# Will this change to a Trainium2 kernel pass its check?

The kernel runs 3 model parts in a row (aimv2, helium, llama1b) on the 8 cores of one Trainium2 chip. It is written with Tile and Bass and kept as a source tree under src/, which a build step joins into one file. The check builds it, runs it in the instruction-level simulator with the race detector on, and compares the outputs with a reference. The source before the change passes.

## The change

~~~diff
--- a/src/helium/attention.py
+++ b/src/helium/attention.py
@@ -33,8 +33,8 @@
     n = attention.mix(k, number, (t + 1) * P, b.v, b.PT[s], b.at["copied", i], b.at["scaled", t])
     k.give(n, ("PT", s))
     k.act.wait(n)
-    k.give(k.act.add(k.nc.scalar.copy(b.mixs[t][:, h, :], bank[:, 0:P])), number)
-    k.act.over(bank, b.mixs[t])
-def send(k, b, t):
-    k.exchange.gather(b.mixR[t][:], b.mixs[t][:], "R p h c -> S p R h c")
+    k.give(k.act.add(k.nc.scalar.copy((b.mixsa, b.mixsb)[h][t][:], bank[:, 0:P])), number)
+    k.act.over(bank, (b.mixsa, b.mixsb)[h][t])
+def send(k, b, t, h):
+    k.exchange.gather((b.mixa, b.mixb)[h][t][:], (b.mixsa, b.mixsb)[h][t][:], "R p c -> S p R c")
 
--- a/src/helium/plan.py
+++ b/src/helium/plan.py
@@ -18,7 +18,8 @@
     **per(TILES, "zown", [P, 2, P], BF16),
     **per(TILES, "diag", [P, P], F32),
     **per(2, "qkb", [P, 3 * P], BF16),
-    **per(TILES, "mixs", [P, HEADS, P], BF16),
+    **per(TILES, "mixsa", [P, P], BF16),
+    **per(TILES, "mixsb", [P, P], BF16),
     **per(TILES, "ys", [P, OUT], BF16),
     **per(TILES, "mean", [P, 1], F32),
     **per(TILES, "r", [P, 1], F32),
@@ -34,7 +35,8 @@
 ROTARY = {"turnA": ([P, 3, P], F32), "turnB": ([P, 3, P], F32)}
 KEYS = {"turnK": ([P, P], F32)}
 RECEIVE = {
-    **per(TILES, "mixR", [P, CORES, HEADS, P], BF16),
+    **per(TILES, "mixa", [P, CORES, P], BF16),
+    **per(TILES, "mixb", [P, CORES, P], BF16),
     **per(TILES, "yN", [P, CORES, OUT], BF16),
 }
 class Plan(Places):
--- a/src/helium/project.py
+++ b/src/helium/project.py
@@ -1,7 +1,7 @@
 from src.common import matmul
 from src.common.arena import HELIUM
-from src.common.types import P, ds
-from src.helium.config import HEADS, OUT, OUT_KT
+from src.common.types import CORES, P, ds
+from src.helium.config import HEADS, OUT
 def own_columns(k, a, b, t):
     b.at["owned", t] = k.pool.add(k.nc.gpsimd.tensor_copy(b.zown[t][:], a.zR[t][:, ds(k.own_slot, 2), :]))
     k.pool.over(b.zown[t], a.zR[t])
@@ -10,11 +10,13 @@
     out = k.bank[number][:, 0:OUT]
     k.take(k.pe, number)
     k.pe.wait(b.at["owned", t])
-    matmul.accumulate(nc, out, [(b.mixR[t][:, i // HEADS, i % HEADS, :], b.wo[:, i, :]) for i in range(OUT_KT)], stop=False)
     for j in range(2):
-        inst = nc.tensor.matmul(out[:, j * P : (j + 1) * P], b.zown[t][:, j, :], k.consts.ident[:], start=False, stop=j == 1)
+        nc.tensor.matmul(out[:, j * P : (j + 1) * P], b.zown[t][:, j, :], k.consts.ident[:], start=j == 0, stop=False)
+    for h, mix in enumerate((b.mixa[t], b.mixb[t])):
+        pairs = [(mix[:, r, :], b.wo[:, HEADS * r + h, :]) for r in range(CORES)]
+        inst = matmul.accumulate(nc, out, pairs, start=False, stop=h == HEADS - 1)
     n = k.pe.add(inst)
-    k.pe.over(b.mixR[t], b.wo, b.zown[t])
+    k.pe.over(b.mixa[t], b.mixb[t], b.wo, b.zown[t])
     k.act.wait(n)
     b.at["projected", t] = k.give(k.act.add(nc.scalar.copy(b.ys[t][:], out)), number)
     k.act.over(k.bank[number], b.ys[t])
--- a/src/outputs.py
+++ b/src/outputs.py
@@ -17,7 +17,7 @@
     k.exchange.close()
 def store_last(k, a, b, c):
     sp = k.nc.sync
-    early = a.mixR + a.x1R + a.dnR + a.zR + a.yN[1:] + b.mixR + b.yN[:1] + [c.xR, c.mixR, *c.kc, c.vc, c.wo, c.wq, c.wkv, b.wo]
+    early = a.mixR + a.x1R + a.dnR + a.zR + a.yN[1:] + b.mixa + b.mixb + b.yN[:1] + [c.xR, c.mixR, *c.kc, c.vc, c.wo, c.wq, c.wkv, b.wo]
     sp.keepalive_nop([sp.lower_ap(t[:]) for t in early])
     k.exchange.store([y0(k, a, 0), y1(k, b, 1), (k.outs[2][:, :], c.yN[:]), y1(k, b, 2)])
 
--- a/src/schedule.py
+++ b/src/schedule.py
@@ -90,17 +90,17 @@
     up, turn, down, send_down, fold, send_z = a_up.products, a_up.turn, a_down.run, a_down.send, a_fold.run, a_fold.send
     sq, products, sums, roots, rounded, spread = h_norm.squares, h_qkv.products, h_norm.sums, h_norm.roots, h_qkv.rounded, h_norm.spread
     swap, values, table, rotate, own = h_qkv.swap, h_qkv.values, h_norm.table, h_qkv.rotate, h_project.own_columns
-    mix = lambda t: [(h_att.mix, b, t, 0), (h_att.mix, b, t, 1), (h_att.send, b, t)]
+    mix = lambda t, h: [(h_att.mix, b, t, h), (h_att.send, b, t, h)]
     return [
         (sq, a, b, 0, act), (h_loads.load_back, b, [a.zR[0]]), (l_loads.load_queries, c, [a.zR[0]]),
         (products, a, b, 0, 0), (rounded, b, 0, 0), (sums, b, 0), (roots, b, 0), (products, a, b, 0, 1), (swap, b, 0, 0),
         (products, a, b, 0, 2), (rounded, b, 0, 1), (rotate, b, 0, 0), (swap, b, 0, 1), (values, b, 0), (spread, b, 0), (table, b, 0), (rotate, b, 0, 1), (own, a, b, 0),
         (warm, 4, 3),
-        (scores, b, 0, 0), (scores, b, 0, 1), (exponents, b, 0, 0), (exponents, b, 0, 1), (fold, a, 2), (send_z, a, 2), (warm, 4, 3), (divide, b, 0, 0), (weights, b, 0, 0, dve), (warm, 4, 1),
-        (divide, b, 0, 1), (weights, b, 0, 1, dve), (warm, 4, 1), *mix(0),
+        (scores, b, 0, 0), (scores, b, 0, 1), (exponents, b, 0, 0), (exponents, b, 0, 1), (fold, a, 2), (send_z, a, 2), (warm, 4, 3), (divide, b, 0, 0), (weights, b, 0, 0, dve), (divide, b, 0, 1), (warm, 4, 1),
+        *mix(0, 0), (weights, b, 0, 1, dve), (warm, 4, 1), *mix(0, 1),
         (turn, a, 3), (down, a, 3, dve, act), (a_up.squares, a, 0, act), (up, a, 0, 0), keys[0], (a_up.sums, a, 0), (a_up.roots, a, 0),
         (a_up.activate, a, 0), (up, a, 0, 1), (send_down, a, 3), (a_up.multiply, a, 0), keys[1], (a_fold.rows, a, 1), (turn, a, 0), (warm, 3, 1),
-        (h_project.run, b, 0), (l_loads.load_front, c, [b.mixR[0]]), (l_loads.load_cache, c, "k", [1], [b.mixR[0]]),
+        (h_project.run, b, 0), (l_loads.load_front, c, [b.mixb[0]]), (l_loads.load_cache, c, "k", [1], [b.mixb[0]]),
         (sq, a, b, 1, dve), (l_enter.pick, b, c), (l_enter.send, c), (products, a, b, 1, 0), (rounded, b, 1, 0), (sums, b, 1), (roots, b, 1),
         (products, a, b, 1, 1), (swap, b, 1, 0), (products, a, b, 1, 2), (rounded, b, 1, 1), (rotate, b, 1, 0), (swap, b, 1, 1), (values, b, 1),
         (spread, b, 1), (table, b, 1), (rotate, b, 1, 1), (own, a, b, 1), (fold, a, 3), (send_z, a, 3), keys[2],
@@ -108,13 +108,13 @@
         (l_enter.gain, c), (l_loads.load_cache, c, "v", [0, 1], [c.xR]), (l_loads.load_back, c, [c.xR]), (exponents, b, 1, 0), (exponents, b, 1, 1),
         (l_qkv.products, c, 0), (l_enter.sums, c), (l_enter.roots, c), (l_qkv.scale_tables, c), (divide, b, 1, 0), (divide, b, 1, 1),
         (l_qkv.products, c, 1), (l_qkv.rotate, c), (weights, b, 1, 0, act), (weights, b, 1, 1, act), keys[3], (a_fold.rows, a, 2), (a_fold.rows, a, 3),
-        (l_scores.spread, c), *mix(1), (outputs.send_first, a, b), (warm, 2, 1), (l_scores.scores, c), (sq, a, b, 2, dve),
+        (l_scores.spread, c), *mix(1, 0), *mix(1, 1), (outputs.send_first, a, b), (warm, 2, 1), (l_scores.scores, c), (sq, a, b, 2, dve),
         (l_scores.exponents, c), (products, a, b, 2, 0), (sums, b, 2), (roots, b, 2), (products, a, b, 2, 1), (rounded, b, 2, 0),
         (l_scores.divide, c), (products, a, b, 2, 2), (rounded, b, 2, 1), (swap, b, 2, 0), (l_mix.turn, c), (values, b, 2),
         (l_mix.values, c), (rotate, b, 2, 0), (swap, b, 2, 1), (spread, b, 2), (table, b, 2), (rotate, b, 2, 1), (own, a, b, 2), (warm, 6, 2),
         (l_mix.lift, c), (l_mix.send, c),
         (scores, b, 2, 0), (scores, b, 2, 1), (exponents, b, 2, 0), (exponents, b, 2, 1), (down, a, 0, dve, act), (send_down, a, 0), (warm, 2, 2),
-        (divide, b, 2, 0), (divide, b, 2, 1), (weights, b, 2, 0, dve), (weights, b, 2, 1, act), *mix(2),
+        (divide, b, 2, 0), (weights, b, 2, 0, dve), (divide, b, 2, 1), *mix(2, 0), (weights, b, 2, 1, act), *mix(2, 1),
         (outputs.store_first, a, b),
         (l_project.run, b, c), (h_project.run, b, 1), (fold, a, 0), (a_fold.rows, a, 0), (warm, 3, 2), (h_project.run, b, 2),
         (outputs.send_last, a, b, c), (outputs.store_last, a, b, c),
~~~

## Review

The diff splits the tile mixR into mixa and mixb and the tile mixs into mixsa and mixsb, and it doubles the gathers per tile. This look asks which lines of src/ name these tiles, the gather call, or the exchange object.

~~~text
$ grep -rnE 'mixR|mixs|\.gather\(|exchange|mixa|mixb' src
src/aimv2/project.py:9:    matmul.accumulate(nc, out, [(p.wo[:, i, :], p.mixR[t][:, i, :]) for i in range(KT)], stop=False)
src/aimv2/project.py:11:    k.pe.over(p.wo, p.mixR[t], p.xs)
src/aimv2/project.py:18:    k.exchange.gather(p.x1R[t][:], p.x1s[t][:], "R p c -> S p R c")
src/aimv2/plan.py:34:    **per(TILES, "mixs", [P, P], BF16),
src/aimv2/plan.py:52:    **per(TILES, "mixR", [P, CORES, P], BF16),
src/aimv2/fold.py:15:    k.exchange.gather(p.zR[t - 1][:], p.ys[t][:], "R p c -> S p R c")
src/aimv2/attention.py:27:    k.give(k.act.add(k.nc.scalar.copy(p.mixs[t][:], bank[:, 0:P])), number)
src/aimv2/attention.py:28:    k.act.over(bank, p.mixs[t])
src/aimv2/attention.py:30:    k.exchange.gather(p.mixR[t][:], p.mixs[t][:], "R p c -> S p R c")
src/aimv2/mlp_down.py:22:    k.exchange.scatter(p.dnR[t][:], p.dns[t][:], "R p S c -> S p R c")
src/outputs.py:11:    k.exchange.collect([rows(a, 1), rows(a, 2), rows(a, 3), block(b, 0)])
src/outputs.py:13:    k.exchange.store([y0(k, a, 1), y0(k, a, 2), y0(k, a, 3), y1(k, b, 0)])
src/outputs.py:15:    k.exchange.gather(c.yN[:], c.ys[:], "R b c -> S b R c")
src/outputs.py:16:    k.exchange.collect([rows(a, 0), block(b, 1), block(b, 2)])
src/outputs.py:17:    k.exchange.close()
src/outputs.py:20:    early = a.mixR + a.x1R + a.dnR + a.zR + a.yN[1:] + b.mixR + b.yN[:1] + [c.xR, c.mixR, *c.kc, c.vc, c.wo, c.wq, c.wkv, b.wo]
src/outputs.py:22:    k.exchange.store([y0(k, a, 0), y1(k, b, 1), (k.outs[2][:, :], c.yN[:]), y1(k, b, 2)])
src/schedule.py:12:from src.common import arena, consts, exchange, gains
src/schedule.py:38:        with exchange.opened(tc, a.received + b.received + c.received, 32) as k.exchange, tc.manual_schedule():
src/schedule.py:103:        (h_project.run, b, 0), (l_loads.load_front, c, [b.mixR[0]]), (l_loads.load_cache, c, "k", [1], [b.mixR[0]]),
src/common/core.py:13:        self.exchange = None
src/llama1b/mix.py:55:    k.give(act.add(nc.scalar.copy(c.mixs[:], bank[:, 0 : 2 * SEQS].rearrange("p (h b) -> p h b", h=2))), BANK)
src/llama1b/mix.py:56:    act.over(bank, c.mixs)
src/llama1b/mix.py:58:    k.exchange.gather(c.mixR[:], c.mixs[:], "R p h b -> S p R h b")
src/llama1b/project.py:8:    matmul.accumulate(nc, out, [(c.mixR[:, i // 2, i % 2, :], c.wo[:, i, :]) for i in range(KT)], stop=False)
src/llama1b/project.py:10:    k.pe.over(c.mixR, c.wo, b.ys[0])
src/llama1b/plan.py:33:    "mixs": ([P, 2, SEQS], BF16),
src/llama1b/plan.py:41:RECEIVE = {"xR": ([P, CORES, 2, SEQS], BF16), "mixR": ([P, CORES, 2, SEQS], BF16), "yN": ([SEQS, CORES, OUT], BF16)}
src/llama1b/enter.py:19:    k.exchange.gather(c.xR[:], c.xs[:], "R p j c -> S p R j c")
src/helium/project.py:13:    matmul.accumulate(nc, out, [(b.mixR[t][:, i // HEADS, i % HEADS, :], b.wo[:, i, :]) for i in range(OUT_KT)], stop=False)
src/helium/project.py:17:    k.pe.over(b.mixR[t], b.wo, b.zown[t])
src/helium/plan.py:21:    **per(TILES, "mixs", [P, HEADS, P], BF16),
src/helium/plan.py:37:    **per(TILES, "mixR", [P, CORES, HEADS, P], BF16),
src/helium/attention.py:36:    k.give(k.act.add(k.nc.scalar.copy(b.mixs[t][:, h, :], bank[:, 0:P])), number)
src/helium/attention.py:37:    k.act.over(bank, b.mixs[t])
src/helium/attention.py:39:    k.exchange.gather(b.mixR[t][:], b.mixs[t][:], "R p h c -> S p R h c")
~~~

The grep listed the tiles' lines and showed exchange.opened at src/schedule.py:38 with the received lists and the argument 32, and the exchange module imported from src/common. This look asks what that module does with the argument 32, what gather issues and increments, and what a reader waits on.

~~~text
$ cat -n src/common/exchange.py | sed -n '1,80p'
1	from contextlib import contextmanager
2	from concourse import mybir
3	from concourse.libnrt import ArmIdentity
4	from concourse.replica_groups import get_dma_mask_from_physical
5	from src.common.types import CORES, EVERYONE
6	NODE = 128
7	class Exchange:
8	    def __init__(self, tc, handle):
9	        self.tc, self.cc = tc, handle
10	        self.free = list(handle.sems)
11	        self.sent, self.count, self.sources = self.free.pop(0), 0, []
12	        self.where = {arm.logical: arm.pa for arm in (ArmIdentity(i, n=NODE) for i in range(NODE))}
13	        masks = [get_dma_mask_from_physical(self.where[r].phys, self.where[0].phys) for r in range(CORES)]
14	        self.arrivals = sum(bin(mask).count("1") for mask in masks)
15	    def broadcast(self, received, sent, **pattern):
16	        sem = self.free.pop(0)
17	        inc = self.cc.remote_dma_broadcast_einops(received, sent, remote_sem=sem, local_sem=self.sent, **pattern)
18	        self.count += self.tc.nc.gpsimd.remote_dma_broadcast_local_sem_inc
19	        self.sources.append(sent)
20	        self.cc.wait_inc(sem, inc, acquire=[received])
21	    def gather(self, received, sent, pattern):
22	        self.broadcast(received, sent, repeat=pattern)
23	    def scatter(self, received, sent, pattern):
24	        self.broadcast(received, sent, rearrange=pattern)
25	    def close(self):
26	        self.cc.wait_inc(self.sent, self.count, acquire_for_writing=self.sources, block_collective=True)
27	    def arms(self, engine):
28	        for arm in self.tc.SwitchCoreId([engine], n=NODE):
29	            rank = arm.logical % CORES
30	            yield arm, rank, self.where[arm.logical - rank]
31	    def collect(self, moves):
32	        sems = [self.free.pop(0) for _ in moves]
33	        for arm, rank, root in self.arms(mybir.EngineType.Pool):
34	            mask = get_dma_mask_from_physical(arm.pa.phys, root.phys)
35	            for sem, (_, slot, sent) in zip(sems, moves):
36	                self.cc.remote_dma(slot(rank), sent, remote_sem=sem, pid=root.pnc, routing_id=root.rid, dma_engine_mask=mask)
37	            if rank == 0:
38	                for sem, (buffer, _, _) in zip(sems, moves):
39	                    self.cc.wait_inc(sem, self.arrivals, acquire=[buffer[:]])
40	    def store(self, pairs):
41	        for _, rank, _ in self.arms(mybir.EngineType.SP):
42	            if rank == 0:
43	                for dst, src in pairs:
44	                    self.tc.nc.sync.dma_start(dst, src)
45	@contextmanager
46	def opened(tc, buffers, count):
47	    with tc.collective(replica_groups=EVERYONE, shared_outs=[b[:] for b in buffers], sems=count) as handle:
48	        yield Exchange(tc, handle)
~~~

Line 11 of exchange.py pops one semaphore for sent, lines 16 and 32 pop one per broadcast and one per collected move, and none is returned there. Hazards: exhausting the 32 of src/schedule.py:38, moved SBUF bytes, engine order, and PSUM banks held longer. How does the schedule open memory and how many sends does it list?

~~~text
$ cat -n src/schedule.py | sed -n '1,80p'
1	from contextlib import ExitStack
2	from src import outputs
3	from src.aimv2 import attention as a_att
4	from src.aimv2 import fold as a_fold
5	from src.aimv2 import loads as a_loads
6	from src.aimv2 import mlp_down as a_down
7	from src.aimv2 import mlp_up as a_up
8	from src.aimv2 import norm as a_norm
9	from src.aimv2 import plan as a_plan
10	from src.aimv2 import project as a_project
11	from src.aimv2 import qkv as a_qkv
12	from src.common import arena, consts, exchange, gains
13	from src.common.core import Core
14	from src.common.play import CUT, play
15	from src.common.warm import warm
16	from src.helium import attention as h_att
17	from src.helium import loads as h_loads
18	from src.helium import norm as h_norm
19	from src.helium import plan as h_plan
20	from src.helium import project as h_project
21	from src.helium import qkv as h_qkv
22	from src.helium import weights as h_weights
23	from src.llama1b import cache as l_cache
24	from src.llama1b import enter as l_enter
25	from src.llama1b import loads as l_loads
26	from src.llama1b import mix as l_mix
27	from src.llama1b import plan as l_plan
28	from src.llama1b import project as l_project
29	from src.llama1b import qkv as l_qkv
30	from src.llama1b import scores as l_scores
31	def run(tc, ins, outs):
32	    with ExitStack() as stack:
33	        k = Core(tc, ins, outs, stack)
34	        a = a_plan.Plan(k.arena)
35	        b = h_plan.Plan(k.arena, a.receive_end)
36	        c = l_plan.Plan(k.arena, b.work_end, b.receive_end)
37	        k.gains = gains.Gains(k.arena, k.consts.end, arena.CONSTS_END)
38	        with exchange.opened(tc, a.received + b.received + c.received, 32) as k.exchange, tc.manual_schedule():
39	            play(k, "enter", enter(k, a, b, c))
40	            play(k, "aimv2", aimv2(k, a, b, c))
41	            play(k, "helium", helium(k, a, b, c))
42	def enter(k, a, b, c):
43	    dve = k.dve
44	    turn, copy, squares = a_norm.turn, a_norm.copy, a_norm.squares
45	    return [
46	        (a_loads.load_entry, a),
47	        (consts.first,), CUT,
48	        (a_loads.load_index,), (a_loads.load_mlp, a), (h_loads.load_angles, b), (h_loads.load_queries, b),
49	        (warm, 7, 4), (turn, a, 0), (copy, a, 0, dve), (squares, a, 0), (warm, 7, 3), CUT,
50	        (gains.turn, 7, 1), CUT,
51	        (turn, a, 1), (copy, a, 1, dve), (squares, a, 1), (turn, a, 2), (copy, a, 2, dve), (squares, a, 2),
52	        (turn, a, 3), (copy, a, 3, dve), (squares, a, 3), (warm, 7, 1), (a_norm.roots, a),
53	        (a_loads.load_own, a),
54	        (consts.rest,), (h_weights.constants, b), CUT,
55	    ]
56	def aimv2(k, a, b, c):
57	    act, dve = k.act, k.dve
58	    scores, exponents, weights, copy, mix, send_mix = a_att.scores, a_att.exponents, a_att.weights, a_att.copy, a_att.mix, a_att.send
59	    project, send_x1 = a_project.run, a_project.send
60	    gain = lambda lane, w, tiles: (a_up.gains, a, lane, w, tiles)
61	    scale = lambda lane, half, tiles: (h_weights.scale, b, lane, half, tiles)
62	    sq, up, sums, roots = a_up.squares, a_up.products, a_up.sums, a_up.roots
63	    activate, multiply, turn, down, send_down = a_up.activate, a_up.multiply, a_up.turn, a_down.run, a_down.send
64	    queries, keys, values = a_qkv.copy_queries, a_qkv.copy_keys, a_qkv.copy_values
65	    return [
66	        (a_qkv.gains_qk, a), (a_qkv.gains_v, a), (a_norm.diagonals, a), (a_qkv.products_qk, a),
67	        (a_qkv.products_v, a, range(6)), (queries, a, 1, 1), (keys, a), (queries, a, 2, 2),
68	        (scores, a, 1), (a_qkv.products_v, a, (6, 7)), (scores, a, 2), (scores, a, 3), (exponents, a, 1), (values, a),
69	        (queries, a, 0, 1), (scores, a, 0), (exponents, a, 2),
70	        (warm, 4, 2), (weights, a, 1), (exponents, a, 3), (warm, 5, 2), (copy, a, 1, dve), (mix, a, 1), (send_mix, a, 1),
71	        (weights, a, 2), (warm, 6, 1), (copy, a, 2, act), (exponents, a, 0), (mix, a, 2), (send_mix, a, 2),
72	        (weights, a, 3), (warm, 5, 2), (copy, a, 3, dve), (mix, a, 3), (send_mix, a, 3),
73	        (gains.turn, 4, 2), (weights, a, 0), (warm, 6, 1), (copy, a, 0, act), (warm, 4, 3),
74	        (project, a, 1), (send_x1, a, 1), gain(dve, a.wg, range(3)), (mix, a, 0),
75	        (project, a, 2), (send_x1, a, 2), gain(dve, a.wg, range(3, 8)), gain(act, a.wu, range(2)),
76	        (project, a, 3), (send_x1, a, 3), (send_mix, a, 0), (h_loads.load_front, b, [a.x1s[3]]), (l_loads.load_cache, c, "k", [0], [a.x1s[3]]), gain(dve, a.wu, range(4, 8)), gain(act, a.wu, range(2, 4)), (warm, 4, 6),
77	        (sq, a, 1, dve),
78	        (up, a, 1, 0), (sums, a, 1), (roots, a, 1), (activate, a, 1), (up, a, 1, 1), (multiply, a, 1),
79	        (turn, a, 1), (down, a, 1, dve, act), (send_down, a, 1),
80	        (sq, a, 2, dve), (up, a, 2, 0), (h_weights.twice, b), (sums, a, 2), (roots, a, 2), scale(dve, 0, range(3)), (activate, a, 2),
~~~

The diff's hunks in src/schedule.py cover lines 90 to 106 and 108 to 120, where the helium sends and the reordered weights and mix calls stand. How many sends of each kind stand there, and which calls stand between scores, weights and mix?

~~~text
$ cat -n src/schedule.py | sed -n '81,150p'
81	        (up, a, 2, 1), (sq, a, 3, act), scale(dve, 0, (3, 4)), (multiply, a, 2), (h_weights.angles, b, (4, 5)), (turn, a, 2),
82	        (project, a, 0), scale(dve, 0, (5, 6, 7)), scale(act, 1, (0,)), scale(dve, 1, (5, 6, 7)), (warm, 2, 1),
83	        (a_fold.run, a, 1), (a_fold.send, a, 1), scale(act, 1, (1, 2, 3)), (down, a, 2, act, act), (send_down, a, 2), scale(act, 1, (4,)),
84	        (h_weights.add_up, b, (0, 1, 2, 3, 5, 6, 7, 4)), (up, a, 3, 0), (sums, a, 3), (roots, a, 3), (activate, a, 3), (up, a, 3, 1), (send_x1, a, 0),
85	        (multiply, a, 3), (warm, 7, 1),
86	    ]
87	def helium(k, a, b, c):
88	    act, dve = k.act, k.dve
89	    scores, exponents, divide, weights, keys = h_att.scores, h_att.exponents, h_att.divide, h_att.weights, l_cache.steps(k, c)
90	    up, turn, down, send_down, fold, send_z = a_up.products, a_up.turn, a_down.run, a_down.send, a_fold.run, a_fold.send
91	    sq, products, sums, roots, rounded, spread = h_norm.squares, h_qkv.products, h_norm.sums, h_norm.roots, h_qkv.rounded, h_norm.spread
92	    swap, values, table, rotate, own = h_qkv.swap, h_qkv.values, h_norm.table, h_qkv.rotate, h_project.own_columns
93	    mix = lambda t: [(h_att.mix, b, t, 0), (h_att.mix, b, t, 1), (h_att.send, b, t)]
94	    return [
95	        (sq, a, b, 0, act), (h_loads.load_back, b, [a.zR[0]]), (l_loads.load_queries, c, [a.zR[0]]),
96	        (products, a, b, 0, 0), (rounded, b, 0, 0), (sums, b, 0), (roots, b, 0), (products, a, b, 0, 1), (swap, b, 0, 0),
97	        (products, a, b, 0, 2), (rounded, b, 0, 1), (rotate, b, 0, 0), (swap, b, 0, 1), (values, b, 0), (spread, b, 0), (table, b, 0), (rotate, b, 0, 1), (own, a, b, 0),
98	        (warm, 4, 3),
99	        (scores, b, 0, 0), (scores, b, 0, 1), (exponents, b, 0, 0), (exponents, b, 0, 1), (fold, a, 2), (send_z, a, 2), (warm, 4, 3), (divide, b, 0, 0), (weights, b, 0, 0, dve), (warm, 4, 1),
100	        (divide, b, 0, 1), (weights, b, 0, 1, dve), (warm, 4, 1), *mix(0),
101	        (turn, a, 3), (down, a, 3, dve, act), (a_up.squares, a, 0, act), (up, a, 0, 0), keys[0], (a_up.sums, a, 0), (a_up.roots, a, 0),
102	        (a_up.activate, a, 0), (up, a, 0, 1), (send_down, a, 3), (a_up.multiply, a, 0), keys[1], (a_fold.rows, a, 1), (turn, a, 0), (warm, 3, 1),
103	        (h_project.run, b, 0), (l_loads.load_front, c, [b.mixR[0]]), (l_loads.load_cache, c, "k", [1], [b.mixR[0]]),
104	        (sq, a, b, 1, dve), (l_enter.pick, b, c), (l_enter.send, c), (products, a, b, 1, 0), (rounded, b, 1, 0), (sums, b, 1), (roots, b, 1),
105	        (products, a, b, 1, 1), (swap, b, 1, 0), (products, a, b, 1, 2), (rounded, b, 1, 1), (rotate, b, 1, 0), (swap, b, 1, 1), (values, b, 1),
106	        (spread, b, 1), (table, b, 1), (rotate, b, 1, 1), (own, a, b, 1), (fold, a, 3), (send_z, a, 3), keys[2],
107	        (scores, b, 1, 0), (scores, b, 1, 1), (l_qkv.tables, c),
108	        (l_enter.gain, c), (l_loads.load_cache, c, "v", [0, 1], [c.xR]), (l_loads.load_back, c, [c.xR]), (exponents, b, 1, 0), (exponents, b, 1, 1),
109	        (l_qkv.products, c, 0), (l_enter.sums, c), (l_enter.roots, c), (l_qkv.scale_tables, c), (divide, b, 1, 0), (divide, b, 1, 1),
110	        (l_qkv.products, c, 1), (l_qkv.rotate, c), (weights, b, 1, 0, act), (weights, b, 1, 1, act), keys[3], (a_fold.rows, a, 2), (a_fold.rows, a, 3),
111	        (l_scores.spread, c), *mix(1), (outputs.send_first, a, b), (warm, 2, 1), (l_scores.scores, c), (sq, a, b, 2, dve),
112	        (l_scores.exponents, c), (products, a, b, 2, 0), (sums, b, 2), (roots, b, 2), (products, a, b, 2, 1), (rounded, b, 2, 0),
113	        (l_scores.divide, c), (products, a, b, 2, 2), (rounded, b, 2, 1), (swap, b, 2, 0), (l_mix.turn, c), (values, b, 2),
114	        (l_mix.values, c), (rotate, b, 2, 0), (swap, b, 2, 1), (spread, b, 2), (table, b, 2), (rotate, b, 2, 1), (own, a, b, 2), (warm, 6, 2),
115	        (l_mix.lift, c), (l_mix.send, c),
116	        (scores, b, 2, 0), (scores, b, 2, 1), (exponents, b, 2, 0), (exponents, b, 2, 1), (down, a, 0, dve, act), (send_down, a, 0), (warm, 2, 2),
117	        (divide, b, 2, 0), (divide, b, 2, 1), (weights, b, 2, 0, dve), (weights, b, 2, 1, act), *mix(2),
118	        (outputs.store_first, a, b),
119	        (l_project.run, b, c), (h_project.run, b, 1), (fold, a, 0), (a_fold.rows, a, 0), (warm, 3, 2), (h_project.run, b, 2),
120	        (outputs.send_last, a, b, c), (outputs.store_last, a, b, c),
121	    ]
~~~

The lists show sends of mix 4, x1 4, down 4, z 3 for aimv2, three for helium becoming six, one each for enter, mix and outputs of llama1b, plus seven collected moves. How does src/helium/plan.py place mixs and mixR, and does any position or offset depend on them?

~~~text
$ cat -n src/helium/plan.py | sed -n '1,70p'
1	from src.common import arena
2	from src.common.places import Places, per
3	from src.common.types import BF16, CORES, F32, P
4	from src.helium.config import COLUMNS, HEADS, KT, OUT, OUT_KT, TILES
5	WEIGHTS = {
6	    "wqkv": ([P, KT, COLUMNS], BF16),
7	    "wtwin": ([P, KT, COLUMNS], BF16),
8	    "wo": ([P, OUT_KT, OUT], BF16),
9	}
10	WORK = {
11	    "cosn": ([P, TILES, 64], BF16),
12	    "sinn": ([P, TILES, 64], BF16),
13	    "twice": ([P, 2, TILES, 64, 2], BF16),
14	    "angles": ([P, 2, TILES * P], BF16),
15	    "onesf": ([P, P], F32),
16	    "qkT": ([P, HEADS + 1, TILES * P], BF16),
17	    "v": ([P, TILES, P], BF16),
18	    **per(TILES, "zown", [P, 2, P], BF16),
19	    **per(TILES, "diag", [P, P], F32),
20	    **per(2, "qkb", [P, 3 * P], BF16),
21	    **per(TILES, "mixs", [P, HEADS, P], BF16),
22	    **per(TILES, "ys", [P, OUT], BF16),
23	    **per(TILES, "mean", [P, 1], F32),
24	    **per(TILES, "r", [P, 1], F32),
25	    **per(TILES, "rq", [P, 1], F32),
26	    **per(TILES * HEADS, "shift", [P, 1], F32),
27	    **per(TILES * HEADS, "nmax", [P, 1], F32),
28	    **per(TILES * HEADS, "rsum", [P, 1], F32),
29	    **per(TILES * HEADS, "rinv", [P, 1], F32),
30	}
31	SOFTMAX = {**per(3, "P", [P, TILES * P], BF16), **per(3, "PT", [P, TILES, P], BF16)}
32	FOURTH = {"P3": ([P, TILES * P], BF16), "PT3": ([P, TILES, P], BF16)}
33	SQUARES = per(2, "sq", [P, KT, P], BF16)
34	ROTARY = {"turnA": ([P, 3, P], F32), "turnB": ([P, 3, P], F32)}
35	KEYS = {"turnK": ([P, P], F32)}
36	RECEIVE = {
37	    **per(TILES, "mixR", [P, CORES, HEADS, P], BF16),
38	    **per(TILES, "yN", [P, CORES, OUT], BF16),
39	}
40	class Plan(Places):
41	    def __init__(self, arena_, receive_at):
42	        super().__init__(arena_, "h_")
43	        self.at = {}
44	        self.lay(WEIGHTS, arena.WEIGHTS2, arena.WEIGHTS2_END)
45	        self.work_end = self.lay({**WORK, **KEYS}, arena.WORK2, arena.WORK2_END)
46	        self.lay(ROTARY, self.lay(SOFTMAX, arena.SOFTMAX1, arena.HEADS1), arena.HEADS1)
47	        self.lay(FOURTH, arena.WEIGHTS1 + 6 * arena.K, arena.WEIGHTS1 + 8 * arena.K)
48	        self.lay(SQUARES, arena.HEADS1, arena.HIDDEN1)
49	        self.receive_end = self.receive(RECEIVE, receive_at, arena.RECEIVE_END)
~~~

The diff hunk in src/helium/plan.py hands its tables to Places. Which lines of src/ define the placing, its alignment, its limits and the ends such as CONSTS_END?

~~~text
$ grep -rnE '.*' src/common/arena.py
1:from types import SimpleNamespace
2:from src.common.types import BF16, F32, P
3:SLAB = 207 * 1024
4:BANKS = 8
5:K = 1024
6:ENTRY, ENTRY_KEYS, ENTRY_END = 0, 16 * K, 24 * K
7:WEIGHTS1, WEIGHTS1_END = 24 * K, 49 * K
8:WORK1, WORK1_END = 49 * K, 88 * K
9:SOFTMAX1 = WORK1
10:HEADS1 = WORK1 + 8 * K
11:HIDDEN1, HIDDEN1_END = WORK1 + 12 * K, WORK1 + 12 * K + 7040
12:DOWN1 = WORK1_END - 11 * K
13:WEIGHTS2, WEIGHTS2_END = 88 * K, 112 * K
14:TWIN2, TWIN2_END = WEIGHTS2 + 8 * K, WEIGHTS2 + 16 * K
15:WORK2, WORK2_END = 112 * K, 132 * K
16:CONSTS, CONSTS_END = 132 * K, 136 * K
17:RECEIVE, RECEIVE_END = 136 * K, 206 * K
18:assert RECEIVE_END <= SLAB
19:AIMV2 = SimpleNamespace(
20:    rows=(0, 1, 2, 3), q=4, k=5, v=6, table=7,
21:    scores=(0, 1, 2, 3), weights=(4, 7), mix=(5, 6), project=(7, 1, 2, 3),
22:    gate=(4, 4, 6, 4), up=(5, 5, 7, 5), hidden=(0, 1), down=((6, 7), (2, 3), (2, 3), (2, 3)),
23:    fold=(2, 6, 2, 2), out=(2, 3, 3, 3),
24:)
25:HELIUM = SimpleNamespace(
26:    norm=(1, 0), raw=((6, 7), (6, 7), (4, 5)), swapped=(4, 5, 7), scores=((6, 7), (6, 7), (4, 5)), weights=(0, 1), project=(2, 6, 7),
27:)
28:LLAMA1B = SimpleNamespace(chain=3, qkv=2, past=2, values=2, keys=(6, 7, 4, 5))
29:class Arena:
30:    def __init__(self, nc, stack):
31:        self.nc = nc
32:        self.slab = stack.enter_context(nc.sbuf_tensor("slab", [P, SLAB // 2], BF16))
33:        self.base = nc.sbuf_base - SLAB
34:        self.bank = [stack.enter_context(nc.psum_tensor(f"bank{i}", [P, 512], F32)) for i in range(BANKS)]
35:        self.used = {}
36:    def place(self, name, shape, dtype, at, end=SLAB):
37:        size = 2 if dtype == BF16 else 4
38:        for n in shape[1:]:
39:            size *= n
40:        assert at % 64 == 0 and at + size <= end, (name, at, size, end)
(50 lines in all)
~~~

src/helium/plan.py lines 45 and 49 lay WORK by sequence up to WORK2_END and receive up to RECEIVE_END; the split keeps each byte sum. Arena line 26 puts helium banks on (0, 1) for weights. In the diff's src/helium/attention.py, who takes and gives those banks and PT, and who sets copied and scaled?

~~~text
$ cat -n src/helium/attention.py | sed -n '1,60p'
1	from src.common import attention
2	from src.common.arena import HELIUM
3	from src.common.types import P
4	from src.helium.config import HEADS
5	def slot(t, h):
6	    return (t * HEADS + h) % 4
7	def scores(k, b, t, h):
8	    nc, number, i, keys = k.nc, HELIUM.scores[t][h], t * HEADS + h, (t + 1) * P
9	    bank = k.bank[number]
10	    k.take(k.pe, number)
11	    k.pe.wait(b.at["rotated", t])
12	    nc.tensor.matmul(bank[:, 0:keys], b.qkT[:, h, t * P : keys], b.qkT[:, HEADS, 0:keys], start=True, stop=False)
13	    b.at["scored", i] = k.pe.add(nc.tensor.matmul(bank[:, t * P : keys], k.consts.ident[:], k.consts.causal[:], start=False, stop=True))
14	    k.pe.over(b.qkT, bank)
15	def exponents(k, b, t, h):
16	    number, i, keys = HELIUM.scores[t][h], t * HEADS + h, (t + 1) * P
17	    k.take(k.act, ("P", slot(t, h)))
18	    scale = (b.rq[t], b.at["scale", t], b.shift[i])
19	    b.at["powered", i] = attention.exponents(k, number, keys, b.nmax[i], b.P[slot(t, h)], b.rsum[i], b.at["scored", i], scale)
20	    k.act.over(b.rq[t])
21	def divide(k, b, t, h):
22	    i = t * HEADS + h
23	    b.at["divided", i] = attention.divide(k, (t + 1) * P, b.P[slot(t, h)], b.rsum[i], b.rinv[i], b.at["powered", i])
24	def weights(k, b, t, h, lane):
25	    number, i, keys, s = HELIUM.weights[h], t * HEADS + h, (t + 1) * P, slot(t, h)
26	    n = attention.turn(k, number, keys, b.P[s], b.at.get(("divided", i)))
27	    k.give(n, ("P", s))
28	    k.take(lane, ("PT", s))
29	    b.at["copied", i] = attention.copy(k, number, keys, b.PT[s], n, lane)
30	def mix(k, b, t, h):
31	    number, i, s = HELIUM.scores[t][h], t * HEADS + h, slot(t, h)
32	    bank = k.bank[number]
33	    n = attention.mix(k, number, (t + 1) * P, b.v, b.PT[s], b.at["copied", i], b.at["scaled", t])
34	    k.give(n, ("PT", s))
35	    k.act.wait(n)
36	    k.give(k.act.add(k.nc.scalar.copy(b.mixs[t][:, h, :], bank[:, 0:P])), number)
37	    k.act.over(bank, b.mixs[t])
38	def send(k, b, t):
39	    k.exchange.gather(b.mixR[t][:], b.mixs[t][:], "R p h c -> S p R h c")
~~~

The diff's src/helium/project.py starts the sum with start on j equal to 0 alone, so columns P to 2P are first written with start False. Which lines of the docs say how far start clears PSUM, the written columns or a whole bank?

~~~text
$ grep -rnE 'start=|start flag|zero region|start_tensor|pending.?zero|accumulat.*(bank|flag|start)' docs
(library or docs, not printed)
~~~

docs/trainium-docs/memories/02-psum.md lines 124 to 129 say that on TRN2 start resets the written bits, not the data, across the bank that holds the output, in each group of 32 partitions that the matmul writes, and that a following matmul with start False replaces what lies in the bytes there that were left unwritten. The product with zown writes all 128 partitions, so columns P to 2P stay right. With 1 + 24 + 7 semaphores for 32, does the library's collective hand out all the asked ones?

~~~text
$ grep -rnE 'def (collective|wait_inc|remote_dma_broadcast_einops|keepalive_nop|remote_dma)\b|shared_outs|self\.sems|sems:|remote_dma_broadcast_local_sem_inc|len\(.*sems\)|range\(sems\)|MAX_SEM' lib/concourse
(library or docs, not printed)
~~~

That grep printed declarations in lib/concourse/bass.py and kernels but not Tile's collective limits, so that question is still open. From src/helium/plan.py's lay and receive and the diff's accumulate with start False: how do the places under src/common round an offset, and does accumulate take start?

~~~text
$ grep -rnE '\bstart\b|\b64\b|\bat\b|\.used|self\.place|\.received|def (lay|receive|per|accumulate|give|take|over|wait)\b' src/common
src/common/warm.py:5:        inst = nc.tensor.matmul(bank[:], zeros[:, 0:128], zeros[:], start=True, stop=True)
src/common/arena.py:35:        self.used = {}
src/common/arena.py:36:    def place(self, name, shape, dtype, at, end=SLAB):
src/common/arena.py:40:        assert at % 64 == 0 and at + size <= end, (name, at, size, end)
src/common/arena.py:41:        tensor = self.nc.alloc_sbuf_tensor_at(name, list(shape), dtype, offset=self.base + at)
src/common/arena.py:42:        self.used[name] = (at, at + size)
src/common/arena.py:43:        return tensor, -(-(at + size) // 64) * 64
src/common/arena.py:44:    def lay(self, places, at, end, prefix=""):
src/common/arena.py:47:            out[name], at = self.place(prefix + name, shape, dtype, at, end)
src/common/arena.py:48:        return out, at
src/common/gains.py:10:    def __init__(self, arena_, at, end):
src/common/gains.py:12:        self.first, at = arena_.place("gain_rows1", [8, P], BF16, at, end)
src/common/gains.py:13:        self.second, at = arena_.place("gain_rows2", [16, P], BF16, at, end)
src/common/gains.py:14:        self.third, self.end = arena_.place("gain_rows3", [PAIRS, 2 * P], BF16, at, end)
src/common/gains.py:31:    at = (0, rows)[which - 1]
src/common/gains.py:33:        nc.tensor.transpose(wide(bank)[:, at + n * b : at + n * (b + 1)], steps[:, b, :], ident[0:n, 0:n])
src/common/gains.py:34:    at = (n * step, 0)[which - 1]
src/common/gains.py:35:    mark = k.pe.add(nc.tensor.transpose(wide(bank)[:, at : at + rows], raw[:], ident[0:rows, 0:rows]))
src/common/core.py:15:    def take(self, lane, *names):
src/common/core.py:24:    def give(self, mark, *names):
src/common/lanes.py:24:    def wait(self, *marks):
src/common/lanes.py:31:    def over(self, *tensors):
src/common/consts.py:11:    "own_key": ([64, 16], BF16),
src/common/consts.py:45:    k.pool.add(g.affine_select(pairs[:, :, 0], pairs[:, :, 0], [[-2, 64]], ALU.is_equal, 0.0, base=-1, channel_multiplier=1))
src/common/consts.py:46:    k.pool.add(g.affine_select(pairs[:, :, 1], c.ones[:, 0:64], [[-2, 64]], ALU.is_equal, 0.0, base=0, channel_multiplier=1))
src/common/consts.py:50:    n = k.pool.add(g.affine_select(c.own_key[:], c.zeros[0:64, 0:16], [[-4, 16]], ALU.is_ge, NEG, base=0, channel_multiplier=1))
src/common/places.py:1:def per(n, name, shape, dtype):
src/common/places.py:6:    def lay(self, places, at, end):
src/common/places.py:7:        tensors, at = self.arena.lay(places, at, end, self.prefix)
src/common/places.py:13:        return at
src/common/places.py:14:    def receive(self, places, at, end):
src/common/places.py:16:        at = self.lay(places, at, end)
src/common/places.py:17:        self.received = [t for t in self.all_tensors() if id(t) not in before]
src/common/places.py:18:        return at
src/common/matmul.py:2:def accumulate(nc, out, pairs, start=True, stop=True):
src/common/matmul.py:6:        inst = nc.tensor.matmul(out, lhsT, rhs, start=start and i == 0, stop=stop and i == len(pairs) - 1)
~~~

src/common/arena.py line 43 rounds each end to 64 bytes and src/common/matmul.py line 2 takes start, so the split of 512 into two of 256 and of 4096 into two of 2048 bytes shifts no end. From line 44 of arena.py: which lay, receive or place calls in src/ could put another tile into those bytes?

~~~text
$ grep -rnE '\.lay\(|\.receive\(|\.place\(|alloc_sbuf|at\["scaled"|local_sem|remote_sem|free\.pop|\(k, b\.|HEADS = |TILES = |\bOUT = |\.setdefault|rstrip|isdigit' src
src/aimv2/config.py:2:TILES = TOKENS // 128
src/aimv2/plan.py:22:HEADS = {
src/aimv2/plan.py:62:        self.lay(ENTRY, arena.ENTRY, arena.ENTRY_KEYS)
src/aimv2/plan.py:63:        self.lay(TURNED, arena.ENTRY_KEYS, arena.ENTRY_END)
src/aimv2/plan.py:64:        self.lay(SQUARES, arena.ENTRY_KEYS, arena.ENTRY_END)
src/aimv2/plan.py:65:        self.lay(WEIGHTS, arena.WEIGHTS1, arena.WEIGHTS1_END)
src/aimv2/plan.py:66:        self.lay(SOFTMAX, arena.SOFTMAX1, arena.HEADS1)
src/aimv2/plan.py:67:        self.lay(HEADS, arena.HEADS1, arena.HIDDEN1)
src/aimv2/plan.py:68:        self.lay(ROWS, arena.HIDDEN1, arena.HIDDEN1_END)
src/aimv2/plan.py:69:        self.lay(WORK, arena.HIDDEN1_END, arena.DOWN1)
src/aimv2/plan.py:70:        self.lay(DOWN, arena.DOWN1, arena.WORK1_END)
src/aimv2/plan.py:71:        self.receive_end = self.receive(RECEIVE, arena.RECEIVE, arena.RECEIVE_END)
src/common/arena.py:41:        tensor = self.nc.alloc_sbuf_tensor_at(name, list(shape), dtype, offset=self.base + at)
src/common/arena.py:47:            out[name], at = self.place(prefix + name, shape, dtype, at, end)
src/common/gains.py:11:        self.entry, _ = arena_.place("gain_entry", [PARTS, STEP * P], BF16, arena.HIDDEN1, arena.HIDDEN1_END)
src/common/gains.py:12:        self.first, at = arena_.place("gain_rows1", [8, P], BF16, at, end)
src/common/gains.py:13:        self.second, at = arena_.place("gain_rows2", [16, P], BF16, at, end)
src/common/gains.py:14:        self.third, self.end = arena_.place("gain_rows3", [PAIRS, 2 * P], BF16, at, end)
src/common/stream.py:24:                done.setdefault((self.ring[i], count[i]), []).append(tensor[:])
src/common/lanes.py:32:        self.done.setdefault((self.sem, self.n), []).extend(t[:] for t in tensors)
src/common/consts.py:22:        self.tensors, self.end = arena_.lay(PLACES, arena.CONSTS, arena.CONSTS_END)
src/common/places.py:7:        tensors, at = self.arena.lay(places, at, end, self.prefix)
src/common/places.py:9:            if name[-1].isdigit():
src/common/places.py:10:                self.__dict__.setdefault(name[:-1], []).append(tensor)
src/common/places.py:16:        at = self.lay(places, at, end)
src/common/exchange.py:11:        self.sent, self.count, self.sources = self.free.pop(0), 0, []
src/common/exchange.py:16:        sem = self.free.pop(0)
src/common/exchange.py:17:        inc = self.cc.remote_dma_broadcast_einops(received, sent, remote_sem=sem, local_sem=self.sent, **pattern)
src/common/exchange.py:18:        self.count += self.tc.nc.gpsimd.remote_dma_broadcast_local_sem_inc
src/common/exchange.py:32:        sems = [self.free.pop(0) for _ in moves]
src/common/exchange.py:36:                self.cc.remote_dma(slot(rank), sent, remote_sem=sem, pid=root.pnc, routing_id=root.rid, dma_engine_mask=mask)
src/build.py:146:        lines = [x.encode() for x in self.text.rstrip("\n").split("\n")]
src/llama1b/config.py:3:TILES = PAST // 128
src/llama1b/config.py:8:OUT = 256
src/llama1b/plan.py:46:        self.lay(CACHE, arena.ENTRY, arena.ENTRY_END)
src/llama1b/plan.py:47:        self.lay(FRONT_A, arena.TWIN2, arena.TWIN2_END)
src/llama1b/plan.py:48:        self.lay(SPREAD, self.lay(FRONT_B, arena.WEIGHTS1, arena.WEIGHTS1 + 4 * arena.K), arena.WEIGHTS1 + 6 * arena.K)
src/llama1b/plan.py:49:        self.lay(BACK, arena.RECEIVE, arena.RECEIVE + 8 * arena.K)
src/llama1b/plan.py:50:        self.lay(EARLY, work_at, arena.WORK2_END)
src/llama1b/plan.py:52:        self.lay(TURN_A, rows, rows + 1408)
(57 lines in all)
~~~

The grep shows src/llama1b/plan.py laying tiles at work_at, at fixed regions and, on line 52, in 1408 bytes from an offset called rows, while BACK lies in the first 8 K of RECEIVE. Do those rows or the lays after them fall on helium's mixsa, mixsb, mixa or mixb?

~~~text
$ cat -n src/llama1b/plan.py | sed -n '1,70p'
1	from src.common import arena
2	from src.common.places import Places, per
3	from src.common.types import BF16, CORES, F32, P
4	from src.llama1b.config import HEAD, HEADS, KT, OUT, PAIRS, PAST, QUARTERS, ROWS, SEQS, TILES
5	CACHE = {
6	    **per(2, "kc", [P, SEQS // 2, TILES, HEAD], BF16),
7	    "keysT": ([P, PAIRS, PAST], BF16),
8	    "vc": ([P, SEQS, TILES, HEAD], BF16),
9	}
10	FRONT_A = {"wq": ([P, KT, HEADS * HEAD], BF16)}
11	FRONT_B = {"wkv": ([P, CORES, 2, 2, HEAD], BF16)}
12	BACK = {"wo": ([P, KT, OUT], BF16)}
13	EARLY = {
14	    "cosn": ([SEQS, 32], BF16),
15	    "sinn": ([SEQS, 32], BF16),
16	    "xs": ([P, 2, SEQS], BF16),
17	    "ownT": ([SEQS, QUARTERS, P], BF16),
18	    "mixq": ([P, QUARTERS, HEAD], BF16),
19	    "trigr": ([SEQS, 2, 2, 32], F32),
20	}
21	TURN_A = {"turnA": ([SEQS, HEADS + 1, HEAD], F32), "vnew": ([SEQS, HEAD], BF16)}
22	TURN_B = {"turnB": ([SEQS, HEADS + 1, HEAD], F32), "knew": ([P, SEQS], BF16)}
23	TURNED = {"turned": ([SEQS, HEADS + 1, HEAD], BF16)}
24	SPREAD = {
25	    "spread": ([P, PAIRS * (ROWS + 8)], BF16),
26	    "trig": ([SEQS, 2, 2, 32], F32),
27	}
28	TAIL = {
29	    "sq": ([P, KT, SEQS], BF16),
30	    "xg": ([P, KT, SEQS], BF16),
31	    "weights": ([ROWS, PAST + SEQS], BF16),
32	    "weightsT": ([P, TILES, ROWS], BF16),
33	    "mixs": ([P, 2, SEQS], BF16),
34	    "ys": ([SEQS, OUT], BF16),
35	    "mean": ([SEQS, 1], F32),
36	    "r": ([SEQS, 1], F32),
37	    "nmax": ([ROWS, 3], F32),
38	    "rsum": ([ROWS, 3], F32),
39	    "rinv": ([ROWS, 1], F32),
40	}
41	RECEIVE = {"xR": ([P, CORES, 2, SEQS], BF16), "mixR": ([P, CORES, 2, SEQS], BF16), "yN": ([SEQS, CORES, OUT], BF16)}
42	class Plan(Places):
43	    def __init__(self, arena_, work_at, receive_at):
44	        super().__init__(arena_, "l_")
45	        self.at = {}
46	        self.lay(CACHE, arena.ENTRY, arena.ENTRY_END)
47	        self.lay(FRONT_A, arena.TWIN2, arena.TWIN2_END)
48	        self.lay(SPREAD, self.lay(FRONT_B, arena.WEIGHTS1, arena.WEIGHTS1 + 4 * arena.K), arena.WEIGHTS1 + 6 * arena.K)
49	        self.lay(BACK, arena.RECEIVE, arena.RECEIVE + 8 * arena.K)
50	        self.lay(EARLY, work_at, arena.WORK2_END)
51	        rows = arena.HIDDEN1
52	        self.lay(TURN_A, rows, rows + 1408)
53	        self.lay(TURN_B, rows + 2 * 1408, rows + 3 * 1408)
54	        self.lay(TURNED, rows + 4 * 1408, rows + 4 * 1408 + 704)
55	        self.lay(TAIL, self.receive(RECEIVE, receive_at, arena.RECEIVE_END), arena.SLAB)
~~~

src/llama1b/plan.py lines 46 to 55 place no llama1b tile on helium's mix tiles: lines 46 to 49 and 51 to 54 use regions outside WORK2 and outside the b receive area, while lines 50 and 55 start at work_end and receive_end. Open: Tile's own collective limits, and the bodies of take, give and the copies. Does the changed kernel pass?

## Verdict

1. The change splits mixs and mixR per head, sends each head separately, moves mix(0) and mix(2) of head 0 ahead of weights of head 1, and starts the projection with zown.
2. Semaphores: exchange.py lines 11, 16 and 32 pop 1 for sent, one per broadcast, one per collected move. Broadcasts: mix 4, x1 4, down 4, z 3, helium 6, llama1b 3, which is 24. Moves: 4 + 3 = 7. The sum 1 + 24 + 7 = 32 meets schedule.py line 38 exactly. Each broadcast and each collected move keeps its own semaphore; line 18 adds to the local count.
3. Memory: arena.py line 43 rounds to 64. Per tile, 512 = 2 x 256 and 4096 = 2 x 2048 bytes, so work_end and receive_end stay. llama1b/plan.py lines 46 to 55 avoid these bytes.
4. PSUM: the start at j = 0 clears the written bits of the whole bank, so j = 1 overwrites; later products add, and the last one stops. Index HEADS * r + h matches the old i.
5. Order: helium/attention.py lines 7 to 36 use separate banks and PT slots per head; mix waits on its own copied mark. Lines 21 to 29 set no scaled mark, so it is set before the moved span. No waiting cycle shows in these lines.
6. Weightiest risk: semaphore supply, which fits. Tile's collective limits and the bodies of take and give were not read and stay open, weighed as likely harmless.

Forecast: passes.

## The check

~~~text
tile_stack_aimv2_helium_llama1b.py: 45 modules, 1664 lines
Relative error of output 0 in the simulator: 3.684e-03
Relative error of output 1 in the simulator: 6.046e-03
Relative error of output 2 in the simulator: 7.653e-03
1 passed
~~~

## What the pass rests on

The check passed, which leaves the reason open. The terms read so far give 1 + 24 + 7 = 32 pops against the 32 of src/schedule.py line 38. In src/outputs.py, named by the diff, which function makes the last pops, and in what order do gather, collect and close stand?

~~~text
$ cat -n src/outputs.py | sed -n '1,24p'
1	from src.common.types import P
2	def rows(a, t):
3	    return a.yN[t], lambda r: a.yN[t][:, r, :], a.yn[t][:]
4	def block(b, t):
5	    return b.yN[t], lambda r: b.yN[t][:, r, :], b.ys[t][:]
6	def y0(k, a, t):
7	    return k.outs[0][t * P : (t + 1) * P, :].rearrange("p (r c) -> p r c", c=P), a.yN[t][:]
8	def y1(k, b, t):
9	    return k.outs[1][t * P : (t + 1) * P, :], b.yN[t][:]
10	def send_first(k, a, b):
11	    k.exchange.collect([rows(a, 1), rows(a, 2), rows(a, 3), block(b, 0)])
12	def store_first(k, a, b):
13	    k.exchange.store([y0(k, a, 1), y0(k, a, 2), y0(k, a, 3), y1(k, b, 0)])
14	def send_last(k, a, b, c):
15	    k.exchange.gather(c.yN[:], c.ys[:], "R b c -> S b R c")
16	    k.exchange.collect([rows(a, 0), block(b, 1), block(b, 2)])
17	    k.exchange.close()
18	def store_last(k, a, b, c):
19	    sp = k.nc.sync
20	    early = a.mixR + a.x1R + a.dnR + a.zR + a.yN[1:] + b.mixa + b.mixb + b.yN[:1] + [c.xR, c.mixR, *c.kc, c.vc, c.wo, c.wq, c.wkv, b.wo]
21	    sp.keepalive_nop([sp.lower_ap(t[:]) for t in early])
22	    k.exchange.store([y0(k, a, 0), y1(k, b, 1), (k.outs[2][:, :], c.yN[:]), y1(k, b, 2)])
~~~

The library side of the count 32 is still open. In lib/concourse/tile.py, which lines take the sems argument of collective?

~~~text
$ grep -rnE '\bsems\b|def collective|def wait_inc' lib/concourse/tile.py
(library or docs, not printed)
~~~

src/outputs.py lines 14 to 17 place gather, then collect of three moves, then close in send_last. Is the thirty-second semaphore really popped, so that one fewer stops the build?

The count 32 in src/schedule.py line 38 gives each broadcast and each collected move a semaphore of its own. Before the change 1 + 21 + 7 = 29 pops were made; the three extra helium gathers make 1 + 24 + 7 = 32, so no spare is left. With 31 slots, the free list should be empty at the last of the three moves of collect at src/outputs.py line 16, and the pop at src/common/exchange.py line 32 should raise an IndexError while the kernel is traced, before any run of the cores.

~~~diff
--- a/src/schedule.py
+++ b/src/schedule.py
@@ -35,7 +35,7 @@
         b = h_plan.Plan(k.arena, a.receive_end)
         c = l_plan.Plan(k.arena, b.work_end, b.receive_end)
         k.gains = gains.Gains(k.arena, k.consts.end, arena.CONSTS_END)
-        with exchange.opened(tc, a.received + b.received + c.received, 32) as k.exchange, tc.manual_schedule():
+        with exchange.opened(tc, a.received + b.received + c.received, 31) as k.exchange, tc.manual_schedule():
             play(k, "enter", enter(k, a, b, c))
             play(k, "aimv2", aimv2(k, a, b, c))
             play(k, "helium", helium(k, a, b, c))
~~~

Likely refused: the build should stop with IndexError, pop from empty list, at src/common/exchange.py line 32, reached from collect in send_last of src/outputs.py line 16; no core should run and no output should be compared.

~~~text
tile_stack_aimv2_helium_llama1b.py: 45 modules, 1664 lines
src/main.py:14: in tile_stack_aimv2_helium_llama1b_kernel
src/schedule.py:41: in schedule__run
src/common/play.py:18: in common_play__play
src/outputs.py:16: in outputs__send_last
src/common/exchange.py:32: in collect
E   IndexError: pop from empty list
1 failed
~~~

## Why

The split gives each helium head its own gather, from mixsa[t] into mixa[t] and from mixsb[t] into mixb[t]. In src/common/exchange.py, line 11 pops one semaphore for sent, line 16 one per gather or scatter, and line 32 one per collected move. The pops rise from 1 + 21 + 7 = 29 to 1 + 24 + 7 = 32, exactly the count in src/schedule.py line 38. With 31, the build stopped at exchange.py line 32, reached from src/outputs.py line 16, with IndexError: pop from empty list. That run bears out the count alone; the runs do not isolate the moved mix calls, the tile layout or the zown-first sum in src/helium/project.py. In these runs the kernel held with 29 or 32 pops from 32 semaphores, and failed when 32 were asked of 31.

Read before the verdict: src/common/exchange.py:1-80, src/schedule.py:1-80, src/schedule.py:81-150, src/helium/plan.py:1-70, src/helium/attention.py:1-60, src/llama1b/plan.py:1-70.
